# Will this change to a Trainium2 kernel pass its check?

The kernel runs 3 model parts in a row (vith, stable3, phimoe) on the 8 cores of one Trainium2 chip. It is written with Tile and Bass and kept as a source tree under src/, which a build step joins into one file. The check builds it, runs it in the instruction-level simulator with the race detector on, and compares the outputs with a reference. The source before the change passes.

## The change

~~~diff
--- a/src/phimoe/plan.py
+++ b/src/phimoe/plan.py
@@ -29,6 +29,7 @@
     ("p.picked", c.CHUNKS * 128 * 2, "p.up", "p.up", 1),
     ("p.silu", 448 * 4, "p.up", "p.up", 1),
     ("p.hidden", 448 * 2, "p.up", "p.up", 1),
+    ("p.turned_slots", 8 * c.SLOTS * 2, "p.up", "p.up", 1),
     ("p.rows", c.D * 2, "p.up", "p.up", 1),
     ("p.turned", c.CHUNKS * 128 * 2, "p.up", "p.up", 1),
     ("p.silud", c.F * 4, "p.up", "p.up", 2),
--- a/src/phimoe/sparse.py
+++ b/src/phimoe/sparse.py
@@ -1,9 +1,8 @@
-from src.common.ctx import ACT, ALU, F32
+from src.common.ctx import ACT, ALU, BF, F32
 from src.phimoe import config as c
 from src.phimoe.select import N
-TILES = [(0, q, slice(0, 128), slice(128 * q, 128 * q + 128)) for q in range(3)]
-TILES += [(0, 3, slice(0, 64), slice(384, 448)), (1, 3, slice(64, 128), slice(0, 64))]
-TILES += [(1, q, slice(0, 128), slice(128 * q - 448, 128 * q - 320)) for q in range(4, 7)]
+BLOCKS = [[(0, 128, 0, 0), (0, 128, 128, 1), (0, 128, 256, 2), (0, 64, 384, 3)], [(64, 64, 0, 3), (0, 128, 64, 4), (0, 128, 192, 5), (0, 128, 320, 6)]]
+HALF = [slice(0, 64), slice(64, 128)]
 def scaled(k, out, ps, m):
     gain, bias = k["p.cols"][:, 0, m : m + 1], k["p.cols"][:, 1, m : m + 1]
     if m % 9 in (1, 3, 5, 7):
@@ -23,20 +22,32 @@
 def hidden(k):
     nc = k.nc
     x = k.sb("p.picked", [128, c.CHUNKS, N])
-    both = [k.ps("mid", [128, c.KD, c.SLOTS]) for _ in range(2)]
+    both = [k.ps("mid", [128, c.F]) for _ in range(2)]
     ahead = picked(k, x)
     chunks = next(ahead)
     while chunks is not None:
         more = next(ahead, None)
         for m in chunks:
             for ps, w in zip(both, (k["p.w_gate"], k["p.w_up"])):
-                for i, (e, q, part, cols) in enumerate(TILES):
-                    nc.tensor.matmul(ps[part, q, :], lhsT=w[:, e, m, cols], rhs=x[:, m, e * c.SLOTS : (e + 1) * c.SLOTS], start=m == 0 and i == 0, stop=m == c.CHUNKS - 1, skip_group_check=True)
+                for e, half in enumerate(HALF):
+                    nc.tensor.matmul(ps[half, :], lhsT=x[:, m, half], rhs=w[:, e, m, :], start=m == 0, stop=m == c.CHUNKS - 1)
         chunks = more
-    silu, hid = k.sb("p.silu", [128, c.KD, c.SLOTS], F32), k.sb("p.hidden", [128, c.KD, c.SLOTS])
+    silu, hid = k.sb("p.silu", [128, c.F], F32), k.sb("p.hidden", [128, c.F])
     nc.scalar.activation(silu[:], both[0][:], ACT.Silu)
     nc.vector.tensor_tensor(hid[:], both[1][:], silu[:], op=ALU.mult)
     return hid
+def turned(k, hid):
+    ps = k.ps("mid", [128, 8, c.SLOTS], BF)
+    out = k.sb("p.turned_slots", [128, 8, c.SLOTS])
+    for e, half in enumerate(HALF):
+        for i, (first, n, col, _) in enumerate(BLOCKS[e]):
+            k.nc.tensor.transpose(ps[first : first + n, 4 * e + i, :], hid[half, col : col + n], k.consts.eye[half, half])
+    for e in range(2):
+        full = slice(4 * e + e, 4 * e + e + 3)
+        (k.nc.scalar.copy if e else k.nc.vector.tensor_copy)(out[:, full, :], ps[:, full, :])
+    k.nc.vector.tensor_copy(out[0:64, 3, :], ps[0:64, 3, :])
+    k.nc.vector.tensor_copy(out[64:128, 4, :], ps[64:128, 4, :])
+    return out
 def down(k, hid):
     nc, w = k.nc, k["p.w_down"]
     out = k.sb("p.rows", [128, c.D])
@@ -45,9 +56,10 @@
         for i in range(2):
             cols = slice(q + 512 * i, q + 512 * i + 512)
             for s in range(4):
-                for e in range(2):
-                    _, block, part, _ = TILES[4 * e + s]
-                    nc.tensor.matmul(ps[64 * e : 64 * e + 64, i, :], lhsT=hid[part, block, :], rhs=w[part, block, cols], start=s == 0, stop=s == 3)
+                for e, half in enumerate(HALF):
+                    first, n, _, chunk = BLOCKS[e][s]
+                    part = slice(first, first + n)
+                    nc.tensor.matmul(ps[half, i, :], lhsT=hid[part, 4 * e + s, :], rhs=w[part, chunk, cols], start=s == 0, stop=s == 3)
             (nc.scalar.copy if i else nc.vector.tensor_copy)(out[:, cols], ps[:, i, :])
     return out
 def spread(k, rows):
@@ -59,5 +71,5 @@
             nc.tensor.matmul(ps[:].rearrange("p s f -> p (s f)"), lhsT=give[:, j, :], rhs=rows[:, q * 512 : (q + 1) * 512], start=True, stop=True)
             (nc.scalar.copy if q % 2 else nc.vector.tensor_copy)(part[:, 2 * q : 2 * q + 2, j, :], ps[:])
 def run(k):
-    spread(k, down(k, hidden(k)))
+    spread(k, down(k, turned(k, hidden(k))))
 
~~~

## Review

The change rewrites hidden and down in src/phimoe/sparse.py and adds turned. What do the unchanged lines show about the tiles picked, both, hidden and rows?

~~~text
$ cat -n src/phimoe/sparse.py | sed -n '1,70p'
1	from src.common.ctx import ACT, ALU, F32
2	from src.phimoe import config as c
3	from src.phimoe.select import N
4	TILES = [(0, q, slice(0, 128), slice(128 * q, 128 * q + 128)) for q in range(3)]
5	TILES += [(0, 3, slice(0, 64), slice(384, 448)), (1, 3, slice(64, 128), slice(0, 64))]
6	TILES += [(1, q, slice(0, 128), slice(128 * q - 448, 128 * q - 320)) for q in range(4, 7)]
7	def scaled(k, out, ps, m):
8	    gain, bias = k["p.cols"][:, 0, m : m + 1], k["p.cols"][:, 1, m : m + 1]
9	    if m % 9 in (1, 3, 5, 7):
10	        k.nc.scalar.activation(out, ps, ACT.Identity, bias=bias, scale=gain)
11	    else:
12	        k.nc.vector.tensor_scalar(out, ps, gain, bias, op0=ALU.mult, op1=ALU.add)
13	def picked(k, out):
14	    h, take = k["p.h"][:].rearrange("p j (q m) -> p j m q", m=c.CHUNKS), k["p.take"]
15	    for q in range(0, c.CHUNKS, 4):
16	        ps = k.ps("wide", [128, 4, N])
17	        for m in range(q, q + 4):
18	            for j in range(2):
19	                k.nc.tensor.matmul(ps[:, m - q, :], lhsT=h[:, j, m, :], rhs=take[:, j, :], start=j == 0, stop=j == 1)
20	        for m in range(q, q + 4):
21	            scaled(k, out[:, m, :], ps[:, m - q, :], m)
22	        yield range(q, q + 4)
23	def hidden(k):
24	    nc = k.nc
25	    x = k.sb("p.picked", [128, c.CHUNKS, N])
26	    both = [k.ps("mid", [128, c.KD, c.SLOTS]) for _ in range(2)]
27	    ahead = picked(k, x)
28	    chunks = next(ahead)
29	    while chunks is not None:
30	        more = next(ahead, None)
31	        for m in chunks:
32	            for ps, w in zip(both, (k["p.w_gate"], k["p.w_up"])):
33	                for i, (e, q, part, cols) in enumerate(TILES):
34	                    nc.tensor.matmul(ps[part, q, :], lhsT=w[:, e, m, cols], rhs=x[:, m, e * c.SLOTS : (e + 1) * c.SLOTS], start=m == 0 and i == 0, stop=m == c.CHUNKS - 1, skip_group_check=True)
35	        chunks = more
36	    silu, hid = k.sb("p.silu", [128, c.KD, c.SLOTS], F32), k.sb("p.hidden", [128, c.KD, c.SLOTS])
37	    nc.scalar.activation(silu[:], both[0][:], ACT.Silu)
38	    nc.vector.tensor_tensor(hid[:], both[1][:], silu[:], op=ALU.mult)
39	    return hid
40	def down(k, hid):
41	    nc, w = k.nc, k["p.w_down"]
42	    out = k.sb("p.rows", [128, c.D])
43	    for q in range(0, c.D, 1024):
44	        ps = k.ps("wide", [128, 2, 512])
45	        for i in range(2):
46	            cols = slice(q + 512 * i, q + 512 * i + 512)
47	            for s in range(4):
48	                for e in range(2):
49	                    _, block, part, _ = TILES[4 * e + s]
50	                    nc.tensor.matmul(ps[64 * e : 64 * e + 64, i, :], lhsT=hid[part, block, :], rhs=w[part, block, cols], start=s == 0, stop=s == 3)
51	            (nc.scalar.copy if i else nc.vector.tensor_copy)(out[:, cols], ps[:, i, :])
52	    return out
53	def spread(k, rows):
54	    nc = k.nc
55	    part, give = k["p.part"], k["p.give"]
56	    for j in range(2):
57	        for q in range(4):
58	            ps = k.ps("mid", [128, 2, c.OWN])
59	            nc.tensor.matmul(ps[:].rearrange("p s f -> p (s f)"), lhsT=give[:, j, :], rhs=rows[:, q * 512 : (q + 1) * 512], start=True, stop=True)
60	            (nc.scalar.copy if q % 2 else nc.vector.tensor_copy)(part[:, 2 * q : 2 * q + 2, j, :], ps[:])
61	def run(k):
62	    spread(k, down(k, hidden(k)))
~~~

The layout code has to be found before any hazard can be judged. Which files does src/ hold?

~~~text
$ wc -l src/*
    1 src/NAME
  206 src/build.py
   55 src/common/arena.py
   73 src/common/attention.py
    4 src/common/clock.py
   24 src/common/consts.py
   31 src/common/ctx.py
   32 src/common/exchange.py
   50 src/common/norm.py
   20 src/common/order.py
   16 src/common/stream.py
   24 src/common/vectors.py
   28 src/main.py
    8 src/phimoe/config.py
   44 src/phimoe/dense.py
   18 src/phimoe/finish.py
   25 src/phimoe/load.py
   37 src/phimoe/norm_in.py
   41 src/phimoe/plan.py
   37 src/phimoe/select.py
   62 src/phimoe/sparse.py
  158 src/schedule.py
   21 src/stable3/attn.py
   11 src/stable3/config.py
   29 src/stable3/fold.py
   16 src/stable3/ln.py
   25 src/stable3/load.py
   26 src/stable3/out.py
   35 src/stable3/plan.py
   46 src/stable3/qkv.py
   11 src/vith/attn.py
   10 src/vith/config.py
   34 src/vith/finish.py
   26 src/vith/fold.py
   21 src/vith/ln_in.py
   29 src/vith/load.py
   27 src/vith/mlp.py
   31 src/vith/out.py
   49 src/vith/plan.py
   20 src/vith/qkv.py
 1461 total
~~~

src/phimoe/sparse.py takes PSUM tiles under the names wide and mid. How does the arena place them?

~~~text
$ cat -n src/common/arena.py | sed -n '1,55p'
1	from concourse import mybir
2	from src.common.ctx import BF
3	CAPACITY = 212800
4	BANK = 2048
5	def fit(when, bufs, key):
6	    placed, out = [], {}
7	    for name, size, first, last, copies in sorted(bufs, key=lambda b: (key(b), b[0])):
8	        size = -(-size // 32) * 32 * copies
9	        a, b = when[first], when[last]
10	        assert a <= b, name
11	        at = 0
12	        for lo, hi in sorted((o, o + s) for o, s, x, y in placed if x <= b and a <= y):
13	            if at + size <= lo:
14	                break
15	            at = max(at, hi)
16	        placed.append((at, size, a, b))
17	        out[name] = at
18	    return out, max(o + s for o, s, _, _ in placed)
19	def solve(stages, bufs):
20	    when = {s: i for i, s in enumerate(stages)}
21	    span = lambda b: when[b[3]] - when[b[2]] + 1
22	    size = lambda b: b[1] * b[4]
23	    weigh = lambda seed: lambda b: -size(b) * span(b) ** 0.5 * (1.0 + (seed * 0.061 * (len(b[0]) * 7 + b[1] % 13) % 1.0) * (seed > 0))
24	    for key in (lambda b: -size(b), lambda b: (-span(b), -size(b)), lambda b: -span(b) * size(b), *(weigh(seed) for seed in range(60))):
25	        out, top = fit(when, bufs, key)
26	        if top <= CAPACITY:
27	            return out
28	    most = max((sum(-(-b[1] // 32) * 32 * b[4] for b in bufs if when[b[2]] <= i <= when[b[3]]), s) for s, i in when.items())
29	    raise ValueError(f"the plan needs {top} bytes of {CAPACITY}; the fullest stage holds {most}")
30	class Arena:
31	    def __init__(self, tc, stages, bufs, banks):
32	        names = [b[0] for b in bufs]
33	        assert len(set(names)) == len(names), "a buffer is planned twice"
34	        self.spec = {b[0]: b for b in bufs}
35	        self.offset = solve(stages, bufs)
36	        self.banks = banks
37	        self.sb_cm = tc.tile_pool(name="arena", bufs=1)
38	        self.ps_cm = tc.psum_pool(name="banks", bufs=1)
39	    def __enter__(self):
40	        self.sbuf, self.psum = self.sb_cm.__enter__(), self.ps_cm.__enter__()
41	        return self
42	    def __exit__(self, *exc):
43	        self.ps_cm.__exit__(*exc)
44	        self.sb_cm.__exit__(*exc)
45	    def sb(self, name, shape, dtype=BF):
46	        _, size, _, _, copies = self.spec[name]
47	        need = mybir.dt.size(dtype)
48	        for n in shape[1:]:
49	            need *= n
50	        assert need <= size, f"{name}: {need} bytes, planned {size}"
51	        return self.sbuf.tile(shape, dtype, name=name, tag=name, bufs=copies, offset=self.offset[name])
52	    def ps(self, tag, shape, dtype):
53	        first, copies, banks = self.banks[tag]
54	        pad = [shape[0], banks * BANK // mybir.dt.size(dtype)]
55	        return self.psum.tile(shape, dtype, name=tag, tag=tag, bufs=copies, offset=first * BANK, padded_shape=pad if len(shape) == 2 else None)
~~~

The bank counts behind these tags matter for the new tiles. What does src/main.py set up?

~~~text
$ cat -n src/main.py | sed -n '1,28p'
1	from src import schedule
2	from src.common.arena import Arena
3	from src.common import consts, vectors
4	from src.common.ctx import BF, Ctx
5	from src.common.exchange import Exchange
6	from src.common.stream import Stream
7	from src.phimoe import plan as p_plan
8	from src.stable3 import plan as s_plan
9	from src.vith import plan as v_plan
10	ALL = ("core_a", "core_b", "hbm")
11	BANKS = {"wide": (0, 2, 2), "mid": (4, 3, 1), "small": (7, 1, 1)}
12	BUFS = consts.BUFS + vectors.BUFS + v_plan.BUFS + s_plan.BUFS + p_plan.BUFS
13	def input_shard_spec():
14	    col, row = (None, ALL), (ALL, None)
15	    return {
16	        "vith_w_q": col, "vith_w_k": col, "vith_w_v": col, "vith_w_up": col, "vith_w_down": row,
17	        "vith_b_q": (ALL,), "vith_b_k": (ALL,), "vith_b_v": (ALL,), "vith_b_up": (ALL,),
18	        "stable3_w_q": col, "stable3_w_k": col, "stable3_w_v": col, "stable3_w_o": col,
19	        "phimoe_w_gate": (ALL, None, None), "phimoe_w_up": (ALL, None, None), "phimoe_w_down": (ALL, None, None),
20	        "phimoe_gates": col,
21	    }
22	def tile_stack_vith_stable3_phimoe_kernel(tc, ins, outs):
23	    k = Ctx(tc, ins, outs)
24	    k.t["dtype"] = BF
25	    with Arena(tc, schedule.STAGES, BUFS, BANKS) as k.arena:
26	        k.consts, k.exchange, k.stream = consts.Consts(k), Exchange(k), Stream(k)
27	        with tc.manual_schedule():
28	            schedule.run_all(k)
~~~

The change reads p.w_gate and p.w_up as rhs, where they were lhsT. How are p.w_gate, p.w_up and p.w_down laid out and loaded in src/phimoe/load.py?

~~~text
$ cat -n src/phimoe/load.py | sed -n '1,25p'
1	from src.common.ctx import F32
2	from src.phimoe import config as c
3	def vectors(k):
4	    nc = k.nc
5	    cols = k.sb("p.cols16", [128, 2, c.CHUNKS])
6	    for i, name in enumerate("gb"):
7	        nc.gpsimd.dma_start(out=cols[:, i, :], in_=k.dram(f"phimoe_{name}_m").rearrange("(p m) -> p m", p=128))
8	    nc.gpsimd.tensor_copy(k.sb("p.cols", [128, 2, c.CHUNKS], F32)[:], cols[:])
9	    raw = k.sb("p.gates16", [128, 2, c.EXPERTS])
10	    nc.gpsimd.dma_start(out=raw[:], in_=k.dram("phimoe_gates").rearrange("(j p) x -> p j x", p=128))
11	    nc.gpsimd.tensor_copy(k.sb("p.gates", [128, 2, c.EXPERTS], F32)[:], raw[:])
12	def inner(k, n):
13	    def parts(t):
14	        for x in range(c.EXPERTS):
15	            rows = k.dram(f"phimoe_w_{n}")[x].rearrange("(p m) f -> p m f", p=128)
16	            for m in range(0, c.CHUNKS, 2):
17	                yield t[:, x, m : m + 2, :], rows[:, m : m + 2, :]
18	    return f"p.w_{n}", [128, c.EXPERTS, c.CHUNKS, c.F], parts
19	def down(k):
20	    rows = k.dram("phimoe_w_down").rearrange("x f d -> (x f) d").rearrange("(m p) d -> p m d", p=128)
21	    def parts(t):
22	        for m in range(c.KD):
23	            for half in (slice(0, c.D // 2), slice(c.D // 2, c.D)):
24	                yield t[:, m, half], rows[:, m, half]
25	    return "p.w_down", [128, c.KD, c.D], parts
~~~

Sizes in bytes need the constants. What are D, F, KD, SLOTS and CHUNKS in src/phimoe/config.py?

~~~text
$ cat -n src/phimoe/config.py | sed -n '1,8p'
1	TOKENS, D, F = 256, 2048, 448
2	EXPERTS = 2
3	CHUNKS = D // 128
4	OWN = D // 8
5	IN, GROUP = 320, 64
6	KD = EXPERTS * F // 128
7	EPS = 1e-6
8	SLOTS = 64
~~~

KD is 7, SLOTS 64, and BANKS gives mid three copies from bank 4. Weights match the chunks of BLOCKS by the rearrange in load.py. Hazards: start flags per half without skip_group_check; transpose operands at partition 64. Where do the docs speak of start and accumulation groups?

~~~text
$ grep -rnE 'start=|accumulation group|zero region|padded_shape|same tag|offset=|Else|skip_group|clear' docs
(library or docs, not printed)
~~~

The docs grep pointed to engines/06-advanced-details.md line 154, which gives the clear of has_written bits by start as bank times 32-partition quadrants, so each half clears only its own. Where do the docs on PSUM speak of quadrants, transposes and bank rules?

~~~text
$ grep -rnE 'transpose.*(PSUM|identity|dtype|partition)|row group|tile_position|quadrant.*(start|bank)|whole banks?|2 KiB bank' docs/trainium-docs
(library or docs, not printed)
~~~

The grep pointed to docs/trainium-docs/engines/01-tensor-engine.md lines 385 to 439. What does it demand of row tiles that write one bank, as the transposes of turned do from partitions 0 to 63 and 64 to 127?

~~~text
$ cat -n docs/trainium-docs/engines/01-tensor-engine.md | sed -n '383,442p'
(library or docs, not printed)
~~~

Row tiles of one tiling mode that write one bank and quadrant unordered collide, and turned uses rows 0 to 63, then 64 to 127, into one bank. What do docs/trainium-docs/memories/02-psum.md and the tile page say of such row tiles?

~~~text
$ grep -rnE '[Rr]ow[- ]til|disjoint row|row_grp.*(race|collid|order|bank)|two matmuls or PE transposes' docs/trainium-docs
(library or docs, not printed)
~~~

The grep pointed to 02-tile.md line 171, where Tile is said not to order such pairs in ordinary code. Where does lib/concourse model or report two PE writes from different row tiles into one bank?

~~~text
$ grep -rnE 'row.?tile|row tiles|row_group|row_grp|PE.*(bank|quadrant).*(race|collision|collide)' lib/concourse
(library or docs, not printed)
~~~

The grep pointed to lib/concourse/race_detector.pyi line 47, which speaks of matmuls from different row tiles. Does the detector count a bank and quadrant pair of transposes as an error, or only as a warning?

~~~text
$ cat -n lib/concourse/race_detector.pyi | sed -n '20,95p'
(library or docs, not printed)
~~~

The stub showed that the detector has a race class, PsumBankConflict, which covers two matmuls from different row tiles writing one bank within one quadrant; transposes are not named there. By the engine page, a transpose is a matmul with transpose mode on. What does the check of the changed kernel report?

## Verdict

1. The change makes hidden compute slots by F, then turned transposes each half, and down reads the turned tile.
2. Values: BLOCKS sends expert 1 columns 0 to 63 to partitions 64 to 127 of chunk 3, as the old TILES did; load.py lays p.w_down out so. The two unwritten halves of blocks 3 and 4 are neither copied nor read. This point is closed.
3. Start flags: a start clears the has_written bits of its bank only in the written 32-partition quadrants, and the halves use different ones. This point is closed.
4. PSUM ring: main.py gives mid three one-bank copies; both takes two, turned one, spread follows their readers. This point is closed.
5. Row tiles: before, hidden contracted over 128 rows. Now transposes of expert 0 read partitions 0 to 63 and those of expert 1 read 64 to 127, thus different PE row tiles, and both write partitions 64 to 127 of the one mid bank. Block 2 at 0 to 127 and block 4 at 64 to 127, with the transpose of block 3 issued between them, have no wait between them; the tile page says Tile orders no such pair. The detector names this PsumBankConflict, a race. This weighs most and likely fires.

Forecast: data race.

## The check

~~~text
tile_stack_vith_stable3_phimoe.py: 38 modules, 1307 lines
E   concourse.bass_interp.WorkerRaceCondition: Worker process crashed during simulation: 1 (exit code 1), 2 (exit code 1), 3 (exit code 1), 4 (exit code 1), 5 (exit code 1), 6 (exit code 1), 7 (exit code 1), 8 (exit code 1)
E   Worker 1 raised bass_rust.PsumBankConflict: PSUM bank conflict (core 0): PE WRITE(mid_4125) and the earlier PE WRITE(mid_4125) both use PSUM bank 4, partitions 0-31, and nothing orders them: the earlier instruction is PE instruction #3225 and engine PE is only synchronized with PE instructions through #3219. PSUM collision: two Tensor Engine matmuls from different row tiles (stationary operands at SBUF partitions 0 and 64, tiling mode 64x128) write the same PSUM bank quadrant (partitions 0-127 and 0-127) without ordering. The PE array runs different row tiles of one tiling mode concurrently; on trn2 this is NRT error 1004 (PSUM_COLLISION) at 4 or more fp32 columns per matmul and silently wrong sums at 1-2 columns. Order the two with a semaphore wait, or put them on different banks. (neuron-cc's scheduler fences such pairs, in a pass concourse does not run; Tile serializes the accesses to each PSUM bank.)
E   Prior Instruction I-4129 :  PE Matmult out=[dt.bfloat16@mid_4125_set+128:[[512, 128], [1, 64]]] in=[dt.bfloat16@c.eye_101_set:[[128, 64], [1, 64]], dt.bfloat16@p.hidden_4122_set+256:[[448, 64], [1, 128]]] start_tensor_calc=True stop_tensor_calc=True is_transpose=True tile_size=(64, 128) tile_position=(0, 0) ldweights=False  layer=timed_kernel
E   Current Instruction I-4132 :  PE Matmult out=[dt.bfloat16@mid_4125_set+320:[[512, 128], [1, 64]]] in=[dt.bfloat16@c.eye_101_set+8256:[[128, 64], [1, 64]], dt.bfloat16@p.hidden_4122_set+28736:[[448, 64], [1, 128]]] start_tensor_calc=True stop_tensor_calc=True is_transpose=True tile_size=(64, 128) tile_position=(64, 0) ldweights=False  layer=timed_kernel
E   Prior WRITE AP: PhysicalAccessPattern(ap=[[512, 128], [1, 64]], offset=128, dtype=dt.bfloat16, dynamic_ap_info=None, memref='mid_4125', memsetref='mid_4125_set', shape_register=None, bass_ap=None)
E   Current WRITE AP: PhysicalAccessPattern(ap=[[512, 128], [1, 64]], offset=320, dtype=dt.bfloat16, dynamic_ap_info=None, memref='mid_4125', memsetref='mid_4125_set', shape_register=None, bass_ap=None)
E   Prior Instruction Traceback:
E     File "test_sim_stack_vith_stable3_phimoe.py", line 1161, in test_tile_stack_vith_stable3_phimoe
E       _rtest()
E     File "test_sim_stack_vith_stable3_phimoe.py", line 867, in test_tile_stack_vith_stable3_phimoe
E       _ret = tile_stack_vith_stable3_phimoe_kernel(tc, ins, outs)
E     File "src/main.py:28, in tile_stack_vith_stable3_phimoe_kernel
E       schedule__run_all(k)
E     File "src/schedule.py:158, in schedule__run_all
E       schedule__phimoe(k)
E     File "src/schedule.py:147, in schedule__phimoe
E       phimoe_sparse__run(k)
E     File "src/phimoe/sparse.py:74, in phimoe_sparse__run
E       phimoe_sparse__spread(k, phimoe_sparse__down(k, phimoe_sparse__turned(k, phimoe_sparse__hidden(k))))
E     File "src/phimoe/sparse.py:44, in phimoe_sparse__turned
E       k.nc.tensor.transpose(ps[first : first + n, 4 * e + i, :], hid[half, col : col + n], k.consts.eye[half, half])
E   Current Instruction Traceback:
E     File "test_sim_stack_vith_stable3_phimoe.py", line 1161, in test_tile_stack_vith_stable3_phimoe
E       _rtest()
E     File "test_sim_stack_vith_stable3_phimoe.py", line 867, in test_tile_stack_vith_stable3_phimoe
E       _ret = tile_stack_vith_stable3_phimoe_kernel(tc, ins, outs)
E     File "src/main.py:28, in tile_stack_vith_stable3_phimoe_kernel
E       schedule__run_all(k)
E     File "src/schedule.py:158, in schedule__run_all
E       schedule__phimoe(k)
E     File "src/schedule.py:147, in schedule__phimoe
E       phimoe_sparse__run(k)
E     File "src/phimoe/sparse.py:74, in phimoe_sparse__run
E       phimoe_sparse__spread(k, phimoe_sparse__down(k, phimoe_sparse__turned(k, phimoe_sparse__hidden(k))))
E     File "src/phimoe/sparse.py:44, in phimoe_sparse__turned
E       k.nc.tensor.transpose(ps[first : first + n, 4 * e + i, :], hid[half, col : col + n], k.consts.eye[half, half])
E   (The other workers' errors are in this exception's `raised`, and on stderr.)
1 failed
~~~

## Finding the cause

The run answered with PsumBankConflict on PE in turned. The pair is block 2 (offset 128 = 2 x 64) against block 5 (offset 320 = 5 x 64), not blocks 2 and 4 as the verdict held. Does one mid bank for each expert remove the pair and pass the check?

The message names two PE transposes from src/phimoe/sparse.py line 44 that write mid_4125 in bank 4, quadrant 0 to 31, without order. Their stationary operands start at SBUF partitions 0 and 64, both in tiling mode 64x128. The change added turned, which takes one mid tile for both experts. hid[half] gives expert 0 rows 0 to 63 and expert 1 rows 64 to 127. The earlier transpose is instruction 3225, and PE had synchronized only through instruction 3219. The PE array runs row tiles of one mode at once. The old hidden used all 128 rows and had no such transposes.

~~~diff
--- a/src/phimoe/sparse.py
+++ b/src/phimoe/sparse.py
@@ -37,16 +37,16 @@
     nc.vector.tensor_tensor(hid[:], both[1][:], silu[:], op=ALU.mult)
     return hid
 def turned(k, hid):
-    ps = k.ps("mid", [128, 8, c.SLOTS], BF)
+    both = [k.ps("mid", [128, 4, c.SLOTS], BF) for _ in HALF]
     out = k.sb("p.turned_slots", [128, 8, c.SLOTS])
     for e, half in enumerate(HALF):
         for i, (first, n, col, _) in enumerate(BLOCKS[e]):
-            k.nc.tensor.transpose(ps[first : first + n, 4 * e + i, :], hid[half, col : col + n], k.consts.eye[half, half])
+            k.nc.tensor.transpose(both[e][first : first + n, i, :], hid[half, col : col + n], k.consts.eye[half, half])
     for e in range(2):
         full = slice(4 * e + e, 4 * e + e + 3)
-        (k.nc.scalar.copy if e else k.nc.vector.tensor_copy)(out[:, full, :], ps[:, full, :])
-    k.nc.vector.tensor_copy(out[0:64, 3, :], ps[0:64, 3, :])
-    k.nc.vector.tensor_copy(out[64:128, 4, :], ps[64:128, 4, :])
+        (k.nc.scalar.copy if e else k.nc.vector.tensor_copy)(out[:, full, :], both[e][:, e : e + 3, :])
+    k.nc.vector.tensor_copy(out[0:64, 3, :], both[0][0:64, 3, :])
+    k.nc.vector.tensor_copy(out[64:128, 4, :], both[1][64:128, 0, :])
     return out
 def down(k, hid):
     nc, w = k.nc, k["p.w_down"]
~~~

The check likely passes. Each bank then gets transposes from one row tile. Of the three mid copies, the first new tile takes the third, and the second takes the slot of the gate sums, which the Silu has read before hid exists, so no cycle of waits is expected.

~~~text
tile_stack_vith_stable3_phimoe.py: 38 modules, 1307 lines
Relative error of output 0 in the simulator: 3.503e-03
Relative error of output 1 in the simulator: 4.906e-03
Relative error of output 2 in the simulator: 5.947e-03
1 passed
~~~

The fix was run again with one part left out at a time (lines of the changed kernel):
- src/phimoe/sparse.py:40: needed; without it: E   NameError: name 'both' is not defined
- src/phimoe/sparse.py:44: needed; without it: E   NameError: name 'ps' is not defined
- src/phimoe/sparse.py:47: needed; without it: E   NameError: name 'ps' is not defined

## Why

In src/phimoe/sparse.py the changed turned put the transposes of both experts into one mid tile, which is one PSUM bank. Expert 0 reads hid from partition 0 and expert 1 from partition 64. The run stopped with PsumBankConflict on mid_4125, bank 4: block 2 (offset 128) and block 5 (offset 320), both in mode 64x128 and both writing partitions 0 to 127, had nothing ordering them on PE. With one mid tile for each expert, and the transposes' inputs and loop order as before, the kernel passed.

In these runs, two transposes of mode 64x128, read from partitions 0 and 64 and writing the same partitions of one bank with nothing ordering them, failed, and a mid tile for each expert held.

Read before the verdict: src/phimoe/sparse.py:1-70, src/common/arena.py:1-55, src/main.py:1-28, src/phimoe/load.py:1-25, src/phimoe/config.py:1-8, docs/trainium-docs/engines/01-tensor-engine.md:383-442, lib/concourse/race_detector.pyi:20-95.
